# Will this change to a Trainium2 kernel pass its check?

The kernel runs 3 model parts in a row (dcn, ernie, nllbd) on the 8 cores of one Trainium2 chip. It is written with Tile and Bass and kept as a source tree under src/, which a build step joins into one file. The check builds it, runs it in the instruction-level simulator with the race detector on, and compares the outputs with a reference. The source before the change passes.

## The change

~~~diff
--- a/src/ernie/out.py
+++ b/src/ernie/out.py
@@ -1,4 +1,5 @@
 from src.common.matmul import accumulate
+from src.common.order import mark
 from src.common.shapes import BF16, F32, P
 def block(k, ex, b):
     nc, parts, mid, rows = k.nc, k.arena[f"ernie.d_all{b}"], k.arena[f"ernie.mid{b}"], k.arena[f"ernie.y{b}"]
@@ -7,7 +8,8 @@
     yT = k.tmp([P, 8, 2, 16], BF16, "yT")
     for odd in range(2):
         pick = lambda ap: ap.rearrange("p (c t two) -> p c t two", c=8, two=2)[:, :, :, odd]
-        nc.vector.tensor_add(yT[:, :, odd, :], pick(acc[:]), pick(mid[:]))
+        inst = nc.vector.tensor_add(yT[:, :, odd, :], pick(acc[:]), pick(mid[:]))
+    mark(k, f"out{b}", inst)
     yield
     ps = k.arena.bank("tp", [32, 8, P], BF16)
     for c in range(8):
--- a/src/ernie/plan.py
+++ b/src/ernie/plan.py
@@ -2,44 +2,48 @@
 from src.common.shapes import F32, P
 from src.common.stream import Load
 from src.ernie.config import BLOCKS, TOKENS
+START = ("nllbd.memory", "ernie.attn1", "tail1")
+ATTN = ("ernie.attn0", "ernie.attn1", "tail2")
+MIXED = ("ernie.attn0", "tail1", "tail2")
+MID = ("ernie.attn1", "tail2", "tail2")
+FFN = ("ernie.ffn0", "tail2", "tail3")
+OUT = ("ernie.ffn0", "tail3", "tail3")
 COLUMNS = [("ernie_g_a", 8), ("ernie_g_m", 8)]
 ROWS = []
 LOADS = [
-    Load("ernie.w_q", "ernie_w_q", (P, 8, 256), "dcn.cross1", "ernie.ffn0", after="c1"),
-    Load("ernie.w_k", "ernie_w_k", (P, 8, P), "dcn.cross1", "ernie.ffn0", after="c1"),
-    Load("ernie.w_v", "ernie_w_v", (P, 8, P), "dcn.cross1", "ernie.ffn0", after="c1"),
-    Load("ernie.w_o", "ernie_w_o", (P, 2, 1024), "dcn.cross1", "ernie.attn2", after="c1"),
-    Load("ernie.w_gate", "ernie_w_gate", (P, 8, 384), "ernie.attn0", "ernie.ffn2", after="qkv0"),
-    Load("ernie.w_up", "ernie_w_up", (P, 8, 384), "ernie.attn0", "ernie.ffn2", after="qkv0"),
-    Load("ernie.w_down", "ernie_w_down", (P, 3, 1024), "ernie.attn0", "ernie.ffn2", after="qkv0"),
+    Load("ernie.w_q", "ernie_w_q", (P, 8, 256), "dcn.cross1", "tail1", after="c1"),
+    Load("ernie.w_k", "ernie_w_k", (P, 8, P), "dcn.cross1", "tail1", after="c1"),
+    Load("ernie.w_v", "ernie_w_v", (P, 8, P), "dcn.cross1", "tail1", after="c1"),
+    Load("ernie.w_o", "ernie_w_o", (P, 2, 1024), "dcn.cross1", "tail2", after="c1"),
+    Load("ernie.w_gate", "ernie_w_gate", (P, 8, 384), "ernie.attn0", "tail3", after="qkv0"),
+    Load("ernie.w_up", "ernie_w_up", (P, 8, 384), "ernie.attn0", "tail3", after="qkv0"),
+    Load("ernie.w_down", "ernie_w_down", (P, 3, 1024), "ernie.attn0", "tail3", after="qkv0"),
 ]
-LAST = "ernie.out2"
-WOVEN = ("nllbd.memory", "ernie.attn0", "ernie.ffn0")
 BUFFERS = [b for load in LOADS for b in load.buffers()] + [
     Buf("ernie.angles", (P, 2, 6, 64), "start", "dcn.deep2"),
     *(Buf(f"ernie.angles{i}", (P, 6, 64, 2), "dcn.deep2", "dcn.deep2") for i in range(2)),
-    Buf("ernie.cos", (P, TOKENS), "dcn.deep2", "ernie.ffn0"),
-    Buf("ernie.sin", (P, TOKENS), "dcn.deep2", "ernie.ffn0"),
-    Buf("ernie.x", (P, 8, P), "dcn.hand", "ernie.mid2"),
-    Buf("ernie.kT", (P, TOKENS), "ernie.attn0", "ernie.attn2"),
-    Buf("ernie.v", (P, 6, P), "ernie.attn0", "ernie.attn2"),
+    Buf("ernie.cos", (P, TOKENS), "dcn.deep2", "tail1"),
+    Buf("ernie.sin", (P, TOKENS), "dcn.deep2", "tail1"),
+    Buf("ernie.x", (P, 8, P), "dcn.hand", "tail2"),
+    Buf("ernie.kT", (P, TOKENS), "nllbd.memory", "tail2"),
+    Buf("ernie.v", (P, 6, P), "nllbd.memory", "tail2"),
 ]
 for b in range(BLOCKS):
     BUFFERS += [
-        Buf(f"ernie.raw{b}", (P, 4, 256), WOVEN[b], WOVEN[b] if b == 2 else f"ernie.attn{b}"),
-        Buf(f"ernie.q{b}", (P, 2, 256), WOVEN[b], f"ernie.attn{b}"),
-        Buf(f"ernie.mix{b}", (P, 2, 256), f"ernie.attn{b}", f"ernie.attn{b}"),
-        *(Buf(f"ernie.probs{b}{h}", (P, 256 * b + 256), f"ernie.attn{b}", f"ernie.attn{b}") for h in range(2)),
-        *(Buf(f"ernie.probsT{b}{l}", (P, 2 * b + 2, 2, P), f"ernie.attn{b}", f"ernie.attn{b}") for l in range(2)),
-        Buf(f"ernie.in{b}", (P, 256), "dcn.hand", "ernie.ffn0"),
-        Buf(f"ernie.in_all{b}", (P, 8, 256), "dcn.hand", f"ernie.attn{b}"),
-        Buf(f"ernie.o_send{b}", (P, 8, 256), f"ernie.attn{b}", LAST if b else "ernie.ffn0"),
-        Buf(f"ernie.o_all{b}", (P, 8, 256), "dcn.hand", f"ernie.mid{b}"),
-        Buf(f"ernie.mid{b}", (P, 256), f"ernie.mid{b}", f"ernie.out{b}", F32),
-        Buf(f"ernie.h{b}", (P, 256), f"ernie.mid{b}", LAST),
-        Buf(f"ernie.h_all{b}", (P, 8, 256), "dcn.hand", f"ernie.ffn{b}"),
-        Buf(f"ernie.d_send{b}", (P, 8, 256), f"ernie.ffn{b}", LAST),
-        Buf(f"ernie.d_all{b}", (P, 8, 256), "dcn.hand", f"ernie.out{b}"),
-        Buf(f"ernie.y{b}", (32, 1024), f"ernie.out{b}", LAST),
+        Buf(f"ernie.in{b}", (P, 256), "dcn.hand", "tail1"),
+        Buf(f"ernie.in_all{b}", (P, 8, 256), "dcn.hand", START[b]),
+        Buf(f"ernie.raw{b}", (P, 4, 256), START[b], START[b]),
+        Buf(f"ernie.q{b}", (P, 2, 256), START[b], MIXED[b]),
+        *(Buf(f"ernie.probs{b}{h}", (P, 256 * b + 256), ATTN[b], MIXED[b]) for h in range(2)),
+        *(Buf(f"ernie.probsT{b}{l}", (P, 2 * b + 2, 2, P), ATTN[b], MIXED[b]) for l in range(2)),
+        Buf(f"ernie.mix{b}", (P, 2, 256), ATTN[b], MIXED[b]),
+        Buf(f"ernie.o_send{b}", (P, 8, 256), MIXED[b], FFN[b]),
+        Buf(f"ernie.o_all{b}", (P, 8, 256), "dcn.hand", MID[b]),
+        Buf(f"ernie.mid{b}", (P, 256), MID[b], OUT[b], F32),
+        Buf(f"ernie.h{b}", (P, 256), MID[b], "tail1" if b == 0 else "tail3"),
+        Buf(f"ernie.h_all{b}", (P, 8, 256), "dcn.hand", FFN[b]),
+        Buf(f"ernie.d_send{b}", (P, 8, 256), FFN[b], "tail2" if b == 0 else "tail3"),
+        Buf(f"ernie.d_all{b}", (P, 8, 256), "dcn.hand", OUT[b]),
+        Buf(f"ernie.y{b}", (32, 1024), OUT[b], "tail2" if b == 0 else "tail3"),
     ]
 
--- a/src/main.py
+++ b/src/main.py
@@ -19,7 +19,7 @@
 def tile_stack_dcn_ernie_nllbd_kernel(tc, ins, outs):
     last = ORDER[-1][-1]
     bufs = BUFFERS + consts.buffers(last)
-    bufs += Vectors.buffers("early", "start", "dcn.x", last) + Vectors.buffers("late", "ernie.attn1", "ernie.attn1", last)
+    bufs += Vectors.buffers("early", "start", "dcn.x", last) + Vectors.buffers("late", "ernie.attn1", "ernie.ffn0", last)
     with (
         tc.sbuf_pool(name="arena", bufs=1) as sbuf,
         tc.sbuf_pool(name="work", bufs=2) as work,
--- a/src/nllbd/flow.py
+++ b/src/nllbd/flow.py
@@ -1,18 +1,12 @@
 from src.nllbd import attn_out, cross_attn, ffn, out, self_attn
-def layer(k, ex, at):
-    at("nllbd.self")
+def layer(k, ex):
     yield from self_attn.mix(k, ex)
     yield
-    at("nllbd.self_out")
     yield from attn_out.add(k, ex, "o", "nllbd.mix_all", "nllbd.x", "nllbd.x1")
-    at("nllbd.cross")
     yield from cross_attn.mix(k, ex)
     yield
-    at("nllbd.cross_out")
     yield from attn_out.add(k, ex, "co", "nllbd.cmix_all", "nllbd.x1", "nllbd.x2")
-    at("nllbd.ffn")
     yield from ffn.partial(k, ex)
     yield
-    at("nllbd.out")
     yield from out.output(k, ex)
 
--- a/src/nllbd/plan.py
+++ b/src/nllbd/plan.py
@@ -8,38 +8,38 @@
 EARLY_COLUMNS = [("nllbd_b_ck", 1)]
 EARLY_ROWS = [[("nllbd_b_cv", 0)]]
 LOADS = [
-    Load("nllbd.mem", "nllbd_mem", (P, 3, 1024), "ernie.attn0", "ernie.attn0", after="qkv0"),
-    Load("nllbd.w_ck", "nllbd_w_ck", (P, 8, P), "ernie.attn0", "ernie.attn1", after="qkv0"),
-    Load("nllbd.w_cv", "nllbd_w_cv", (P, 8, P), "ernie.attn0", "ernie.attn1", after="qkv0"),
-    Load("nllbd.w_q", "nllbd_w_q", (P, 8, P), "ernie.attn0", "nllbd.self", after="qkv0"),
-    Load("nllbd.w_k", "nllbd_w_k", (P, 8, P), "ernie.attn0", "nllbd.self", after="qkv0"),
-    Load("nllbd.w_v", "nllbd_w_v", (P, 8, P), "ernie.attn0", "nllbd.self", after="qkv0"),
-    Load("nllbd.w_o", "nllbd_w_o", (P, 8, P), "ernie.attn0", "nllbd.self_out", after="qkv0"),
-    Load("nllbd.w_cq", "nllbd_w_cq", (P, 8, P), "ernie.attn0", "nllbd.cross", after="qkv0"),
-    Load("nllbd.w_co", "nllbd_w_co", (P, 8, P), "ernie.attn0", "nllbd.cross_out", after="qkv0"),
-    Load("nllbd.w_up", "nllbd_w_up", (P, 8, 512), "ernie.ffn0", "nllbd.ffn", after="ffn0"),
-    Load("nllbd.w_down", "nllbd_w_down", (P, 4, 1024), "ernie.ffn0", "nllbd.ffn", after="ffn0"),
+    Load("nllbd.mem", "nllbd_mem", (P, 3, 1024), "ernie.attn0", "ernie.ffn0", after="qkv0"),
+    Load("nllbd.w_ck", "nllbd_w_ck", (P, 8, P), "ernie.attn0", "ernie.ffn0", after="qkv0"),
+    Load("nllbd.w_cv", "nllbd_w_cv", (P, 8, P), "ernie.attn0", "ernie.ffn0", after="qkv0"),
+    Load("nllbd.w_q", "nllbd_w_q", (P, 8, P), "ernie.attn0", "tail2", after="qkv0"),
+    Load("nllbd.w_k", "nllbd_w_k", (P, 8, P), "ernie.attn0", "tail2", after="qkv0"),
+    Load("nllbd.w_v", "nllbd_w_v", (P, 8, P), "ernie.attn0", "tail2", after="qkv0"),
+    Load("nllbd.w_o", "nllbd_w_o", (P, 8, P), "ernie.attn0", "tail2", after="qkv0"),
+    Load("nllbd.w_cq", "nllbd_w_cq", (P, 8, P), "ernie.attn0", "tail3", after="qkv0"),
+    Load("nllbd.w_co", "nllbd_w_co", (P, 8, P), "ernie.attn0", "tail3", after="qkv0"),
+    Load("nllbd.w_up", "nllbd_w_up", (P, 8, 512), "ernie.out0", "tail3", after="out0"),
+    Load("nllbd.w_down", "nllbd_w_down", (P, 4, 1024), "ernie.out0", "tail3", after="out0"),
 ]
 BUFFERS = [b for load in LOADS for b in load.buffers()] + [
-    Buf("nllbd.memT", (P, 8, MEMORY), "nllbd.memory", "ernie.attn1"),
-    Buf("nllbd.kcT", (P, MEMORY), "nllbd.memory", "nllbd.cross"),
-    Buf("nllbd.vc", (P, 3, P), "nllbd.memory", "nllbd.cross"),
-    Buf("nllbd.x", (P, 1024), "dcn.hand", "nllbd.self_out"),
-    Buf("nllbd.q", (P, 2, N), "nllbd.memory", "nllbd.cross"),
-    Buf("nllbd.mix", (P, N), "nllbd.self", "nllbd.self_out"),
-    Buf("nllbd.mix_all", (P, 8, N), "dcn.hand", "nllbd.self_out"),
-    Buf("nllbd.o", (N, P), "nllbd.self_out", "nllbd.self_out"),
-    Buf("nllbd.o_all", (N, 8, P), "dcn.hand", "nllbd.self_out"),
-    Buf("nllbd.x1", (N, 1024), "nllbd.self_out", "nllbd.cross_out", F32),
-    Buf("nllbd.cmix", (P, N), "nllbd.cross", "nllbd.cross_out"),
-    Buf("nllbd.cmix_all", (P, 8, N), "dcn.hand", "nllbd.cross_out"),
-    Buf("nllbd.co", (N, P), "nllbd.cross_out", "nllbd.cross_out"),
-    Buf("nllbd.co_all", (N, 8, P), "dcn.hand", "nllbd.cross_out"),
-    Buf("nllbd.x2", (N, 1024), "nllbd.cross_out", "nllbd.out", F32),
-    Buf("nllbd.part", (N, 8, P), "nllbd.ffn", "nllbd.out"),
-    Buf("nllbd.part_all", (N, 8, P), "dcn.hand", "nllbd.out"),
-    Buf("nllbd.sum", (N, P), "nllbd.out", "nllbd.out", F32),
-    Buf("nllbd.sum_all", (N, 8, P), "dcn.hand", "nllbd.out", F32),
-    Buf("nllbd.y", (N, 1024), "nllbd.out", "nllbd.out"),
+    Buf("nllbd.memT", (P, 8, MEMORY), "ernie.attn1", "ernie.ffn0"),
+    Buf("nllbd.kcT", (P, MEMORY), "ernie.attn1", "tail3"),
+    Buf("nllbd.vc", (P, 3, P), "ernie.attn1", "tail3"),
+    Buf("nllbd.x", (P, 1024), "dcn.hand", "tail2"),
+    Buf("nllbd.q", (P, 2, N), "tail1", "tail3"),
+    Buf("nllbd.mix", (P, N), "tail1", "tail3"),
+    Buf("nllbd.mix_all", (P, 8, N), "dcn.hand", "tail2"),
+    Buf("nllbd.o", (N, P), "tail1", "tail3"),
+    Buf("nllbd.o_all", (N, 8, P), "dcn.hand", "tail2"),
+    Buf("nllbd.x1", (N, 1024), "tail1", "tail3", F32),
+    Buf("nllbd.cmix", (P, N), "tail2", "tail3"),
+    Buf("nllbd.cmix_all", (P, 8, N), "dcn.hand", "tail3"),
+    Buf("nllbd.co", (N, P), "tail2", "tail3"),
+    Buf("nllbd.co_all", (N, 8, P), "dcn.hand", "tail3"),
+    Buf("nllbd.x2", (N, 1024), "tail2", "tail3", F32),
+    Buf("nllbd.part", (N, 8, P), "tail3", "tail3"),
+    Buf("nllbd.part_all", (N, 8, P), "dcn.hand", "tail3"),
+    Buf("nllbd.sum", (N, P), "tail3", "tail3", F32),
+    Buf("nllbd.sum_all", (N, 8, P), "dcn.hand", "tail3", F32),
+    Buf("nllbd.y", (N, 1024), "tail3", "tail3"),
 ]
 
--- a/src/schedule.py
+++ b/src/schedule.py
@@ -11,10 +11,8 @@
 from src.nllbd import flow as nllbd
 from src.nllbd import memory
 ORDER = [
-    ("start", "dcn.x"), ("dcn.deep1",), ("dcn.deep2",), ("dcn.cross1",), ("dcn.out",), ("dcn.hand",), ("nllbd.memory",), ("ernie.attn0",),
-    ("ernie.attn1", "ernie.mid0"), ("ernie.ffn0", "ernie.mid1"),
-    ("ernie.attn2", "ernie.out0", "ernie.ffn1", "ernie.mid2", "ernie.out1", "ernie.ffn2", "ernie.out2", "nllbd.self", "nllbd.self_out",
-     "nllbd.cross", "nllbd.cross_out", "nllbd.ffn", "nllbd.out"),
+    ("start", "dcn.x"), ("dcn.deep1",), ("dcn.deep2",), ("dcn.cross1",), ("dcn.out",), ("dcn.hand",), ("nllbd.memory",),
+    ("ernie.attn0",), ("ernie.attn1",), ("ernie.ffn0", "ernie.out0"), ("tail1",), ("tail2",), ("tail3",),
 ]
 def _start(k):
     k.nc.scalar.preload_act_table_set("natural_log_exp_and_others")
@@ -66,23 +64,23 @@
         )
         _second_block(k, ex, w)
         _third_block(k, ex, w)
-        w.add(n=nllbd.layer(k, ex, at))
-        w.play("am am am aq aq A O")
+        w.add(n=nllbd.layer(k, ex))
+        w.play("A O")
         at("ernie.attn1")
         k.late.load(k.nc.sync)
-        w.play("q Q b m b M x b X b B T")
+        w.play("qq m xX Q mm bb f")
+        at("ernie.ffn0")
+        k.late.turn()
+        w.play("ff F M bbb pP")
+        at("ernie.out0")
         hand.gather(k, ex, 0)
-        k.late.turn()
-        w.play("f")
-        at("ernie.ffn0")
-        w.play("ff r fffF rr R y Y")
+        w.play("B T n rr n rr n R n cc n y n Y c n cc n C gg n")
         hand.gather(k, ex, 1)
-        w.play("pP")
+        w.play("u n u n U n gg n gg n zG n Z")
         hand.gather(k, ex, 2)
-        at("ernie.out0")
-        w.play("cc n g n c n n c n c n gg C n uu U g n g n n g n n G n Z n")
+        w.play("v n vv n v n s vv SV n")
         hand.gather(k, ex, 3)
-        w.play("s S n vv n v n v n vv V n h H N")
+        w.play("hH N")
         w.finish()
 def _second_block(k, ex, w):
     w.add(
~~~

## Review

The diff changes src/schedule.py: ORDER, the play strings and where at() is called. This look at the file before the change asks which points at() marks and how w.play maps letters to parts.

~~~text
$ cat -n src/schedule.py | sed -n '1,80p'
1	from src.common import consts
2	from src.common.exchange import opened
3	from src.common.fibers import Weave, run
4	from src.common.shapes import BF16
5	from src.dcn import cross, deep, hand
6	from src.dcn import out as dcn_out
7	from src.dcn import x as dcn_x
8	from src.ernie import attention, attn_out, ffn, mid, qkv, rope
9	from src.ernie import out as ernie_out
10	from src.ernie.config import BLOCKS
11	from src.nllbd import flow as nllbd
12	from src.nllbd import memory
13	ORDER = [
14	    ("start", "dcn.x"), ("dcn.deep1",), ("dcn.deep2",), ("dcn.cross1",), ("dcn.out",), ("dcn.hand",), ("nllbd.memory",), ("ernie.attn0",),
15	    ("ernie.attn1", "ernie.mid0"), ("ernie.ffn0", "ernie.mid1"),
16	    ("ernie.attn2", "ernie.out0", "ernie.ffn1", "ernie.mid2", "ernie.out1", "ernie.ffn2", "ernie.out2", "nllbd.self", "nllbd.self_out",
17	     "nllbd.cross", "nllbd.cross_out", "nllbd.ffn", "nllbd.out"),
18	]
19	def _start(k):
20	    k.nc.scalar.preload_act_table_set("natural_log_exp_and_others")
21	    k.stream.advance("start")
22	    dcn_x.load_die(k)
23	    k.vec.load(k.nc.scalar)
24	    rope.load(k)
25	    k.stream.advance("dcn.x")
26	    consts.build(k)
27	    dcn_x.load_own(k)
28	def _dcn(k, at):
29	    received = [k.arena[f"dcn.{n}"][:] for n in ("z_all", "part_all0", "part_all1")]
30	    with opened(k, len(received), received, dies_only=True) as ex:
31	        dcn_x.turn_die(k)
32	        k.vec.turn()
33	        cross.first(k, ex)
34	        at("dcn.deep1")
35	        deep.first(k)
36	        dcn_x.turn_own(k)
37	        deep.second(k, ex)
38	        rope.tables(k)
39	        cross.begin(k)
40	        dcn_out.gain(k)
41	        run(cross.second(k))
42	        at("dcn.cross1")
43	        for half in range(2):
44	            deep.reduce(k, half)
45	        return dcn_out.output(k, cross.third(k))
46	def _received(k):
47	    names = ["nllbd.x"] + [f"nllbd.{n}_all" for n in ("mix", "o", "cmix", "co", "part", "sum")]
48	    names += [f"ernie.{n}_all{b}" for n in ("in", "o", "h", "d") for b in range(BLOCKS)]
49	    return [k.arena[n][:] for n in names] + [t[:, :] for t in (*k.y0_all, *k.y1_all)]
50	def _layers(k, at, ss):
51	    k.y0_all = [k.nc.dram_tensor(f"y0_all{j}", [256, 1024], BF16) for j in range(hand.PIECES)]
52	    k.y1_all = [k.nc.dram_tensor(f"y1_all{b}", [256, 1024], BF16) for b in range(BLOCKS)]
53	    at("dcn.hand")
54	    with opened(k, len(_received(k)), _received(k)) as ex:
55	        hand.send(k, ex, ss)
56	        at("nllbd.memory")
57	        run(qkv.block(k, 0))
58	        at("ernie.attn0")
59	        w = Weave(
60	            m=memory.keys_values(k),
61	            a=attention.block(k, 0),
62	            o=attn_out.block(k, ex, 0),
63	            x=mid.block(k, ex, 0),
64	            f=ffn.block(k, ex, 0),
65	            p=ernie_out.block(k, ex, 0),
66	        )
67	        _second_block(k, ex, w)
68	        _third_block(k, ex, w)
69	        w.add(n=nllbd.layer(k, ex, at))
70	        w.play("am am am aq aq A O")
71	        at("ernie.attn1")
72	        k.late.load(k.nc.sync)
73	        w.play("q Q b m b M x b X b B T")
74	        hand.gather(k, ex, 0)
75	        k.late.turn()
76	        w.play("f")
77	        at("ernie.ffn0")
78	        w.play("ff r fffF rr R y Y")
79	        hand.gather(k, ex, 1)
80	        w.play("pP")
~~~

The marked points printed so far from the layers on are dcn.hand, nllbd.memory, ernie.attn0, ernie.attn1 and ernie.ffn0; letters m, a, o, x, f, p and n are mapped, and the second and third blocks are not shown yet. This look asks for the remaining play lines, the letters of those blocks, and the definition of at(), since the diff adds no at("tail1") in the hunks.

~~~text
$ cat -n src/schedule.py | sed -n '80,150p'
80	        w.play("pP")
81	        hand.gather(k, ex, 2)
82	        at("ernie.out0")
83	        w.play("cc n g n c n n c n c n gg C n uu U g n g n n g n n G n Z n")
84	        hand.gather(k, ex, 3)
85	        w.play("s S n vv n v n v n vv V n h H N")
86	        w.finish()
87	def _second_block(k, ex, w):
88	    w.add(
89	        q=qkv.block(k, 1),
90	        b=attention.block(k, 1),
91	        t=attn_out.block(k, ex, 1),
92	        y=mid.block(k, ex, 1),
93	        g=ffn.block(k, ex, 1),
94	        s=ernie_out.block(k, ex, 1),
95	    )
96	def _third_block(k, ex, w):
97	    w.add(
98	        r=qkv.block(k, 2),
99	        c=attention.block(k, 2),
100	        u=attn_out.block(k, ex, 2),
101	        z=mid.block(k, ex, 2),
102	        v=ffn.block(k, ex, 2),
103	        h=ernie_out.block(k, ex, 2),
104	    )
105	def run_all(k):
106	    at = lambda stage: k.stream.advance(stage)
107	    with k.tc.manual_schedule():
108	        _start(k)
109	        _layers(k, at, _dcn(k, at))
~~~

The printed lines gave the letters of blocks 1 and 2 and showed at() calling k.stream.advance, line 106; what advance does was not in them. The diff gives many ernie and nllbd Bufs the stages tail1, tail2 and tail3, so this look at the arena asks how first and last stages become addresses, and whether ORDER tuples share one index.

~~~text
$ cat -n src/common/arena.py | sed -n '1,80p'
1	from dataclasses import dataclass
2	from src.common.shapes import BANK, BF16, nbytes
3	ARENA_BYTES = 176 * 1024
4	RESTS = (4, 3, 2, 1, 0)
5	RINGS = {
6	    "acc": (0, 1, 2, 3),
7	    "rows": (4, 5, 0, 1),
8	    "score": (0, 1, 2, 3),
9	    "wide": (0, 2),
10	    "dense": (4, 5),
11	    "tp": (6, 7),
12	    "aux": (6, 7),
13	}
14	@dataclass(frozen=True)
15	class Buf:
16	    name: str
17	    shape: tuple
18	    first: str
19	    last: str
20	    dtype: object = BF16
21	    @property
22	    def size(self):
23	        return -(-nbytes(self.shape, self.dtype) // 32) * 32
24	def _slack(placed, lo, hi, first, last):
25	    slack = 99
26	    for o, size, f, l in placed:
27	        if o < hi and lo < o + size:
28	            gap = max(first - l, f - last)
29	            if gap <= 0:
30	                return None
31	            slack = min(slack, gap)
32	    return slack
33	def _place(bufs, at, limit, rest):
34	    placed, out = [], {}
35	    for b in bufs:
36	        first, last = at[b.first], at[b.last]
37	        assert first <= last, b
38	        spots = []
39	        for o in sorted({0} | {o + size for o, size, _, _ in placed}):
40	            slack = _slack(placed, o, o + b.size, first, last)
41	            if slack is not None:
42	                spots.append((o + b.size > limit, -min(slack, rest), o))
43	        out[b.name] = min(spots)[2]
44	        placed.append((out[b.name], b.size, first, last))
45	    return out, max(bufs, key=lambda b: out[b.name] + b.size)
46	def solve(bufs, order, limit=ARENA_BYTES, rounds=60):
47	    at = {s: i for i, stages in enumerate(order) for s in stages}
48	    for rest in RESTS:
49	        todo = sorted(bufs, key=lambda b: (-b.size, at[b.first], b.name))
50	        for _ in range(rounds):
51	            out, top = _place(todo, at, limit, rest)
52	            if out[top.name] + top.size <= limit:
53	                return out
54	            todo.remove(top)
55	            todo.insert(0, top)
56	    raise AssertionError(f"the arena is too small: {top.name} ends at {out[top.name] + top.size}")
57	class Arena:
58	    def __init__(self, sbuf, psum, bufs, order):
59	        self.sbuf, self.psum = sbuf, psum
60	        self.bufs = {b.name: b for b in bufs}
61	        self.offsets = solve(bufs, order)
62	        self.tiles, self.turn = {}, {}
63	    def __getitem__(self, name):
64	        if name not in self.tiles:
65	            b = self.bufs[name]
66	            self.tiles[name] = self.sbuf.tile(list(b.shape), b.dtype, offset=self.offsets[name], name=name.replace(".", "_"))
67	        return self.tiles[name]
68	    def bank(self, ring, shape, dtype):
69	        i = self.turn[ring] = self.turn.get(ring, -1) + 1
70	        starts = RINGS[ring]
71	        return self.psum.tile(list(shape), dtype, offset=starts[i % len(starts)] * BANK, name=f"{ring}{i}")
~~~

The at() call at line 106 of src/schedule.py goes to k.stream.advance, and src/ernie/plan.py takes Load from src.common.stream. This look asks what advance issues at a stage and what after="out0" or after="qkv0" adds to a load.

~~~text
$ cat -n src/common/stream.py | sed -n '1,70p'
1	from dataclasses import dataclass
2	from src.common.arena import Buf
3	from src.common.order import wait_for
4	RING = 16
5	@dataclass(frozen=True)
6	class Load:
7	    name: str
8	    source: str
9	    shape: tuple
10	    at: str
11	    last: str
12	    parts: int = 1
13	    after: str = ""
14	    first: int = 0
15	    def buffers(self):
16	        p, chunks, width = self.shape
17	        return [Buf(f"{self.name}.{i}", (p, chunks // self.parts, width), self.at, self.last) for i in range(self.parts)]
18	class Weight:
19	    def __init__(self, k, load):
20	        self.tiles = [k.arena[b.name] for b in load.buffers()]
21	        self.step = load.shape[1] // load.parts
22	    def __getitem__(self, at):
23	        rows, c, columns = at
24	        return self.tiles[c // self.step][rows, c % self.step, columns]
25	class Stream:
26	    def __init__(self, k, loads):
27	        self.k, self.loads, self.count = k, {x.name: x for x in loads}, 0
28	        self.ring = [k.tc.alloc_semaphore(f"stream{i}") for i in range(RING)]
29	    def weight(self, name):
30	        return Weight(self.k, self.loads[name])
31	    def advance(self, stage):
32	        for load in self.loads.values():
33	            if load.at == stage:
34	                self._issue(load)
35	    def _issue(self, load):
36	        k = self.k
37	        src = k.ins[load.source].rearrange("(c p) n -> p c n", p=load.shape[0])
38	        step = load.shape[1] // load.parts
39	        for i, buf in enumerate(load.buffers()):
40	            dst, sem = k.arena[buf.name], self.ring[self.count % RING]
41	            self.count += 1
42	            with k.tc.tile_critical(name=f"load_{self.count}", done={(sem, 16): [dst[:]]}) as section:
43	                k.nc.sync.dma_start(out=dst[:], in_=src[:, load.first + step * i : load.first + step * (i + 1), :]).then_inc(sem, 16)
44	            if load.after:
45	                wait_for(k, section, load.after)
~~~

The arena gives an address free to a later Buf when its first stage index exceeds the other's last, line 28, and lines 64 to 66 create the tile at first use; advance issues loads on nc.sync, and after adds wait_for. Which Buf, Load, mark or wait_for lines in src/dcn name stages, and does one outside the diff name a stage that the new ORDER drops?

~~~text
$ grep -rnE 'Buf\(|Load\(|mark\(|wait_for\(|"(ernie|nllbd)\.(mid|attn2|out|ffn[12]|self|cross|ffn)[a-z0-9_]*"|hand\.gather|\bturn\(|tail' src/dcn
src/dcn/cross.py:13:        mark(k, "z", k.nc.scalar.activation(out, split(acc[:]), ACT.Identity, bias=bias[:, q : q + 1]))
src/dcn/cross.py:26:        mark(k, "c1", nc.vector.tensor_mul(t[:], acc[:], x0[:, at]))
src/dcn/plan.py:7:    Load("dcn.w_c0", "dcn_w_c0", (P, 8, 256), "start", "dcn.deep1"),
src/dcn/plan.py:8:    Load("dcn.w_d1", "dcn_w_d1", (P, 8, 512), "dcn.x", "dcn.deep1", parts=2),
src/dcn/plan.py:9:    Load("dcn.w_d2", "dcn_w_d2", (P, 4, 1024), "dcn.x", "dcn.deep2"),
src/dcn/plan.py:10:    Load("dcn.w_c1", "dcn_w_c1", (P, 8, 1024), "dcn.x", "dcn.cross1", parts=2),
src/dcn/plan.py:11:    Load("dcn.w_c2", "dcn_w_c2", (P, 8, 1024), "dcn.deep1", "dcn.out", parts=2, after="z"),
src/dcn/plan.py:12:    Load("dcn.w_d3", "dcn_w_d3", (P, 8, 1024), "dcn.deep1", "dcn.out", parts=2),
src/dcn/plan.py:15:    Buf("dcn.x", (P, 1024), "start", "dcn.out"),
src/dcn/plan.py:16:    Buf("dcn.xT", (P, 8, P), "start", "dcn.cross1"),
src/dcn/plan.py:17:    Buf("dcn.z", (P, 4, 256), "dcn.deep1", "dcn.out"),
src/dcn/plan.py:18:    Buf("dcn.z_all", (P, 4, 256), "start", "dcn.cross1"),
src/dcn/plan.py:19:    *(Buf(f"dcn.x_die{b}", (P, 1024), "start", "dcn.x") for b in range(4)),
src/dcn/plan.py:20:    Buf("dcn.xT_die", (P, 8, 512), "dcn.x", "dcn.deep1"),
src/dcn/plan.py:21:    Buf("dcn.h1T", (P, 4, 512), "dcn.deep1", "dcn.deep2"),
src/dcn/plan.py:22:    Buf("dcn.part0", (P, 4, 512), "dcn.deep2", "dcn.out"),
src/dcn/plan.py:23:    Buf("dcn.part1", (P, 4, 512), "dcn.deep2", "dcn.out"),
src/dcn/plan.py:24:    Buf("dcn.part_all0", (P, 4, 512), "start", "dcn.out"),
src/dcn/plan.py:25:    Buf("dcn.part_all1", (P, 4, 512), "start", "dcn.out"),
src/dcn/plan.py:26:    Buf("dcn.h2T", (P, 8, P), "dcn.out", "dcn.out"),
src/dcn/plan.py:27:    Buf("dcn.x1", (P, 1024), "dcn.cross1", "dcn.cross1", F32),
src/dcn/plan.py:28:    Buf("dcn.x2", (P, 1024), "dcn.cross1", "dcn.out", F32),
src/dcn/plan.py:29:    Buf("dcn.x3", (P, 1024), "dcn.out", "dcn.out", F32),
src/dcn/plan.py:30:    Buf("dcn.gain", (P, 1024), "dcn.cross1", "dcn.out"),
src/dcn/plan.py:31:    Buf("dcn.x1T", (P, 8, P), "dcn.cross1", "dcn.cross1"),
src/dcn/plan.py:32:    Buf("dcn.normed", (P, 1024), "dcn.hand", "dcn.hand"),
src/dcn/plan.py:33:    Buf("dcn.sum", (P, 512), "dcn.out", "dcn.out", F32),
src/dcn/plan.py:34:    *(Buf(f"dcn.c1{n}", (P, 512), "dcn.cross1", "dcn.cross1", F32) for n in range(2)),
src/dcn/plan.py:35:    *(Buf(f"dcn.c2{n}", (P, 512), "dcn.out", "dcn.out", F32) for n in range(2)),
src/dcn/plan.py:36:    *(Buf(f"dcn.x2b{n}", (P, 512), "dcn.cross1", "dcn.cross1") for n in range(2)),
src/dcn/plan.py:37:    *(Buf(f"dcn.x2T{n}", (P, 4, P), "dcn.cross1", "dcn.cross1") for n in range(2)),
src/dcn/plan.py:38:    *(Buf(f"dcn.xn{n}", (P, 512), "dcn.out", "dcn.out", F32) for n in range(2)),
src/dcn/plan.py:39:    Buf("dcn.junk", (P, 512), "dcn.out", "dcn.out"),
src/dcn/plan.py:40:    Buf("dcn.y", (P, 1024), "dcn.out", "ernie.out0"),
~~~

The diff adds mark(k, "out0") in src/ernie/out.py and loads with after="out0"; this look asks where src/common defines mark and wait_for.

~~~text
$ grep -rnE 'def |mark|marks|Buf\(|wait_ge|then_inc|wait_for|tile_critical|arena\[' src/common
src/common/fibers.py:2:    def __init__(self, **fibers):
src/common/fibers.py:4:    def add(self, **fibers):
src/common/fibers.py:7:    def play(self, pattern):
src/common/fibers.py:16:    def finish(self):
src/common/fibers.py:19:def run(*fibers):
src/common/arena.py:22:    def size(self):
src/common/arena.py:24:def _slack(placed, lo, hi, first, last):
src/common/arena.py:33:def _place(bufs, at, limit, rest):
src/common/arena.py:46:def solve(bufs, order, limit=ARENA_BYTES, rounds=60):
src/common/arena.py:58:    def __init__(self, sbuf, psum, bufs, order):
src/common/arena.py:63:    def __getitem__(self, name):
src/common/arena.py:68:    def bank(self, ring, shape, dtype):
src/common/stream.py:3:from src.common.order import wait_for
src/common/stream.py:15:    def buffers(self):
src/common/stream.py:17:        return [Buf(f"{self.name}.{i}", (p, chunks // self.parts, width), self.at, self.last) for i in range(self.parts)]
src/common/stream.py:19:    def __init__(self, k, load):
src/common/stream.py:20:        self.tiles = [k.arena[b.name] for b in load.buffers()]
src/common/stream.py:22:    def __getitem__(self, at):
src/common/stream.py:26:    def __init__(self, k, loads):
src/common/stream.py:29:    def weight(self, name):
src/common/stream.py:31:    def advance(self, stage):
src/common/stream.py:35:    def _issue(self, load):
src/common/stream.py:40:            dst, sem = k.arena[buf.name], self.ring[self.count % RING]
src/common/stream.py:42:            with k.tc.tile_critical(name=f"load_{self.count}", done={(sem, 16): [dst[:]]}) as section:
src/common/stream.py:43:                k.nc.sync.dma_start(out=dst[:], in_=src[:, load.first + step * i : load.first + step * (i + 1), :]).then_inc(sem, 16)
src/common/stream.py:45:                wait_for(k, section, load.after)
src/common/order.py:3:def mark(k, name, inst):
src/common/order.py:4:    k.marks[name] = inst.ins
src/common/order.py:5:def wait_for(k, section, name):
src/common/order.py:6:    k.tc.add_manual_dep(section, k.marks[name].name, SYNC, reason=f"after {name}")
src/common/project.py:3:def opened(k, rows, biases):
src/common/project.py:9:def project(k, xT, w, rows, chunks, biases):
src/common/evac.py:1:def copy(k, dst, src):
src/common/consts.py:6:def buffers(last):
src/common/consts.py:8:        Buf("ident", (P, P), "start", last),
src/common/consts.py:9:        Buf("ones", (P, P), "start", last),
src/common/consts.py:10:        Buf("mask", (P, P), "start", last),
src/common/consts.py:11:        Buf("rot", (P, P), "start", last),
src/common/consts.py:12:        Buf("sel", (P, SELECTORS, P), "start", last),
src/common/consts.py:13:        Buf("heads", (P, 2), "start", last, F32),
(86 lines in all)
~~~

All stages of src/dcn/plan.py exist in the new ORDER; its line 40 ends dcn.y at ernie.out0, which fell in the last group of the old ORDER but stands before tail1 now. Where does hand.send or hand.gather, whose four calls the diff moves, read dcn.y?

~~~text
$ cat -n src/dcn/hand.py | sed -n '1,60p'
1	from src.common.matmul import turn_chunks
2	from src.common.norms import inverse_root
3	from src.common.shapes import ALU, F32, P
4	from src.common.store import store_rows
5	from src.ernie.config import BLOCKS, EPS
6	PIECES = 4
7	def send(k, ex, ss):
8	    nc, y, scale = k.nc, k.arena["dcn.y"], k.tmp([P, 1], F32, "rstd")
9	    inverse_root(k, scale[:], ss[:, :1], 1.0 / 1024, EPS)
10	    hn = k.arena["dcn.normed"]
11	    nc.vector.tensor_scalar(out=hn[:], in0=y[:], scalar1=scale[:], scalar2=None, op0=ALU.mult)
12	    ps = turn_chunks(k, hn, P, 8)
13	    gain = k.vec.column("ernie_g_a").unsqueeze(2).to_broadcast([P, 8, 32])
14	    for b in range(BLOCKS):
15	        at = slice(32 * (b + 1), 32 * (b + 2))
16	        h = k.arena[f"ernie.in{b}"]
17	        nc.vector.tensor_mul(h[:].rearrange("p (c t) -> p c t", c=8), ps[:, :, at], gain)
18	        ex.gather(k.arena[f"ernie.in_all{b}"][:], h[:])
19	    ps = turn_chunks(k, y, P, 8)
20	    nc.scalar.copy(k.arena["ernie.x"][:], ps[:])
21	def gather(k, ex, j):
22	    ex.gather(k.y0_all[j][:, :], k.arena["dcn.y"][32 * j : 32 * (j + 1), :], "R q f -> S (R q) f")
23	    store_rows(k, k.outs[0], k.y0_all[j], j)
~~~

gather reads 32 rows of dcn.y at line 22, and the diff moves gathers 0, 1 and 2 past at("ernie.out0"), where gather 3 already stood. Under the new ORDER, lines 28 and 29 of src/common/arena.py let tail1 to tail3 tiles take its bytes. What does Tile do when a tile is created over a live one and the older is read afterwards?

~~~text
$ grep -rnE 'overlap|released|use.after|stale|deadlock' docs
(library or docs, not printed)
~~~

That grep did not show what a late read of dcn.y meets; it pointed to docs/trainium-docs/programming-models/02-tile.md, line 36, on waits for reused bytes. Which lines of that page say how tiles placed by offset, as line 66 of src/common/arena.py does, wait for each other or become invalid?

~~~text
$ grep -rnE 'offset=|same bytes|bytes of|older tile|Pool reuse|dead|overlap' docs/trainium-docs/programming-models/02-tile.md
(library or docs, not printed)
~~~

Of tiles placed by offset the page says, line 48, that the first write of one is held back for the last use of those that were written there before it. Line 62 says that the compile fails at a single instruction whose source and target are different tiles sharing bytes. A tail tile over dcn.y would then wait for hand.gather(3). Does ex.gather in src/common/exchange.py declare its read of dcn.y?

~~~text
$ cat -n src/common/exchange.py | sed -n '1,80p'
1	from contextlib import contextmanager
2	import concourse.bass as bass
3	from concourse import mybir
4	from concourse.replica_groups import get_cc_xor_peer_info
5	from src.common.shapes import GROUP
6	GATHER = "R p f -> S p R f"
7	SCATTER = "R p S f -> S p R f"
8	DIE = 4
9	MASKS = (0x000F, 0x00F0, 0x0F00, 0xF000)
10	ARMS = 256
11	LATEST = 4
12	class Exchange:
13	    def __init__(self, k, cc):
14	        self.k, self.cc, self.free, self.reading = k, cc, list(cc.sems), []
15	    def _semaphores(self):
16	        self.settle(LATEST)
17	        return self.free.pop(0), self.free.pop(0)
18	    def settle(self, keep=0):
19	        while len(self.reading) > keep:
20	            sem, inc, src = self.reading.pop(0)
21	            self.cc.wait_inc(sem, inc, acquire_for_writing=[src], block_collective=True)
22	    def _send(self, dst, src, **how):
23	        sem, read = self._semaphores()
24	        inc = self.cc.remote_dma_broadcast_einops(dst, src, remote_sem=sem, local_sem=read, **how)
25	        self.reading.append((read, self.k.nc.gpsimd.remote_dma_broadcast_local_sem_inc, src))
26	        self.cc.wait_inc(sem, inc, acquire=[dst])
27	    def gather(self, dst, src, pattern=GATHER, **sizes):
28	        self._send(dst, src, repeat=pattern, **({"sizes": sizes} if sizes else {}))
29	    def scatter(self, dst, src, pattern=SCATTER, **sizes):
30	        self._send(dst, src, rearrange=pattern, **({"sizes": sizes} if sizes else {}))
31	    def _to_die(self, dst, part, src):
32	        sem, read = self._semaphores()
33	        for arm in self.k.tc.SwitchCoreId([mybir.EngineType.Pool], n=ARMS):
34	            me, transfers = arm.logical % DIE, []
35	            for mate in range(DIE):
36	                peer = get_cc_xor_peer_info(arm.logical, me ^ mate, node_id_4=arm.node_id_4)
37	                to = bass.Dst(dst[:, me, :], rid=peer.peer_routing_id, pnc=peer.peer_pid, write_sem=sem.sem)
38	                transfers.append(bass.RemoteDMATransfer(dma_engine_mask=MASKS[mate], src=part(mate), dst=to))
39	            self.cc.remote_dma_fused(transfers, local_sem=read)
40	        self.reading.append((read, 16, src[:]))
41	        self.cc.wait_inc(sem, 16, acquire=[dst[:]])
42	    def die_scatter(self, dst, src):
43	        self._to_die(dst, lambda mate: src[:, mate, :], src)
44	    def die_gather(self, dst, src):
45	        self._to_die(dst, lambda mate: src[:], src)
46	@contextmanager
47	def opened(k, transfers, outs, dies_only=False):
48	    with k.tc.collective(replica_groups=GROUP, sems=2 * transfers, shared_outs=outs, alternate_barrier_sems=dies_only) as cc:
49	        ex = Exchange(k, cc)
50	        yield ex
51	        ex.settle()
~~~

To weigh whether a tail tile can fall on the bytes of dcn.y, this look asks for MEMORY and the yields and exchanges of src/nllbd, which the nllbd fibre n plays between the gathers.

~~~text
$ grep -rnE '^N = |^MEMORY|^TOKENS|^SELECTORS|yield|ex\.(gather|scatter|send|reduce|all|to)|arena\["nllbd\.(part|y|x1|x2|sum|o|co|mix|cmix)"?|^def ' src/nllbd
src/nllbd/cross_attn.py:5:def mix(k, ex):
src/nllbd/cross_attn.py:7:    yield from norm.turned(k, hT, k.arena["nllbd.x1"], "c")
src/nllbd/cross_attn.py:8:    yield
src/nllbd/cross_attn.py:10:    yield
src/nllbd/cross_attn.py:12:    yield from attend(k, k.arena["nllbd.cmix"], k.arena["nllbd.kcT"][:], [vc[:, r, :] for r in range(3)], P, causal=False)
src/nllbd/cross_attn.py:13:    ex.gather(k.arena["nllbd.cmix_all"][:], k.arena["nllbd.cmix"][:])
src/nllbd/norm.py:5:def turned(k, hT, x, which):
src/nllbd/norm.py:9:    yield
src/nllbd/norm.py:20:def queries(k, hT, weight, bias):
src/nllbd/config.py:2:MEMORY = 384
src/nllbd/flow.py:2:def layer(k, ex, at):
src/nllbd/flow.py:4:    yield from self_attn.mix(k, ex)
src/nllbd/flow.py:5:    yield
src/nllbd/flow.py:7:    yield from attn_out.add(k, ex, "o", "nllbd.mix_all", "nllbd.x", "nllbd.x1")
src/nllbd/flow.py:9:    yield from cross_attn.mix(k, ex)
src/nllbd/flow.py:10:    yield
src/nllbd/flow.py:12:    yield from attn_out.add(k, ex, "co", "nllbd.cmix_all", "nllbd.x1", "nllbd.x2")
src/nllbd/flow.py:14:    yield from ffn.partial(k, ex)
src/nllbd/flow.py:15:    yield
src/nllbd/flow.py:17:    yield from out.output(k, ex)
src/nllbd/memory.py:5:def keys_values(k):
src/nllbd/memory.py:10:        yield
src/nllbd/memory.py:14:    yield
src/nllbd/self_attn.py:7:def mix(k, ex):
src/nllbd/self_attn.py:10:    yield from norm.turned(k, hT, k.arena["nllbd.x"][:ROWS, :], "a")
src/nllbd/self_attn.py:11:    yield
src/nllbd/self_attn.py:22:    yield
src/nllbd/self_attn.py:23:    yield from attend(k, k.arena["nllbd.mix"], kT[:], [v[:]], ROWS, causal=True)
src/nllbd/self_attn.py:24:    ex.gather(k.arena["nllbd.mix_all"][:], k.arena["nllbd.mix"][:])
src/nllbd/ffn.py:7:def partial(k, ex):
src/nllbd/ffn.py:10:    yield from norm.turned(k, hT, k.arena["nllbd.x2"], "m")
src/nllbd/ffn.py:11:    yield
src/nllbd/ffn.py:19:    yield
src/nllbd/ffn.py:20:    out = k.arena["nllbd.part"]
src/nllbd/ffn.py:25:    ex.scatter(k.arena["nllbd.part_all"][:], out[:])
src/nllbd/attn_out.py:4:def add(k, ex, name, mixed, x, out):
src/nllbd/attn_out.py:10:    ex.gather(y_all[:], y[:])
src/nllbd/attn_out.py:11:    yield
src/nllbd/attend.py:6:def attend(k, out, kT, values, tile, causal):
src/nllbd/attend.py:19:    yield
(47 lines in all)
~~~

_send issues through the collective, records the source for acquire_for_writing, lines 22 to 26, and before each send settles the oldest until LATEST are left, line 16; N and SELECTORS were not shown. What are SELECTORS, N, TOKENS and the Vectors buffers?

~~~text
$ grep -rnE 'SELECTORS =|TOKENS =|\bN\b.*=|^ *(ROWS|N|P|BLOCKS).* = [0-9]|def buffers|Buf\(f?"?\{|Buf\(f?"vec|f"\{name\}|COLUMNS|config import' src
src/main.py:15:EARLY_COLUMNS = dcn_plan.COLUMNS + ernie_plan.COLUMNS + nllbd_plan.EARLY_COLUMNS
src/main.py:29:        k.vec = Vectors(k, "early", EARLY_COLUMNS, EARLY_ROWS)
src/main.py:30:        k.late = Vectors(k, "late", nllbd_plan.COLUMNS, nllbd_plan.ROWS)
src/ernie/config.py:2:BLOCKS = 3
src/ernie/config.py:4:TOKENS = BLOCKS * BLOCK
src/ernie/plan.py:4:from src.ernie.config import BLOCKS, TOKENS
src/ernie/plan.py:5:COLUMNS = [("ernie_g_a", 8), ("ernie_g_m", 8)]
src/ernie/mid.py:4:from src.ernie.config import EPS
src/ernie/attention.py:5:from src.ernie.config import HEADS, SCALE
src/ernie/attn_out.py:3:from src.ernie.config import HEADS
src/nllbd/cross_attn.py:4:from src.nllbd.config import ROWS
src/nllbd/norm.py:4:from src.nllbd.config import EPS, ROWS
src/nllbd/config.py:1:ROWS = 96
src/nllbd/plan.py:4:from src.nllbd.config import MEMORY, ROWS as N
src/nllbd/plan.py:5:COLUMNS = [(f"nllbd_{v}_{n}", 8) for n in "acm" for v in "gb"]
src/nllbd/plan.py:6:COLUMNS += [("nllbd_b_q", 1), ("nllbd_b_k", 1), ("nllbd_b_cq", 1), ("nllbd_b_up", 4)]
src/nllbd/plan.py:8:EARLY_COLUMNS = [("nllbd_b_ck", 1)]
src/nllbd/memory.py:4:from src.nllbd.config import MEMORY
src/nllbd/self_attn.py:6:from src.nllbd.config import ROWS
src/nllbd/ffn.py:6:from src.nllbd.config import ROWS
src/nllbd/attn_out.py:3:from src.nllbd.config import ROWS
src/nllbd/attend.py:5:from src.nllbd.config import HEADS, ROWS, SCALE
src/nllbd/out.py:3:from src.nllbd.config import ROWS
src/schedule.py:10:from src.ernie.config import BLOCKS
src/dcn/hand.py:5:from src.ernie.config import BLOCKS, EPS
src/dcn/hand.py:6:PIECES = 4
src/dcn/plan.py:4:COLUMNS = [("dcn_b_c0", 2), ("dcn_b_d1", 4), ("dcn_b_d2", 8)]
src/dcn/out.py:5:from src.dcn.config import EPS
src/common/stream.py:15:    def buffers(self):
src/common/stream.py:17:        return [Buf(f"{self.name}.{i}", (p, chunks // self.parts, width), self.at, self.last) for i in range(self.parts)]
src/common/consts.py:4:SELECTORS = 16
src/common/consts.py:6:def buffers(last):
src/common/vectors.py:3:COLUMNS = 64
src/common/vectors.py:10:        assert n <= COLUMNS
src/common/vectors.py:16:    def buffers(name, first, turned, last):
src/common/vectors.py:18:            Buf(f"{name}.columns", (P, COLUMNS), turned, last, F32),
src/common/vectors.py:19:            Buf(f"{name}.packed", (P, P), first, turned),
src/common/vectors.py:20:            Buf(f"{name}.rows", (P, 1024), first, last),
src/common/shapes.py:2:P = 128
~~~

SELECTORS is 16, N is 96 and BLOCKS is 3; the value of BLOCK behind TOKENS was not in those lines, so sums with it are estimates. Open hazards: the exact offset chosen beside dcn.y, fibre step counts, and the stage ends of the other tiles. The hazard of most weight is the lifetime of dcn.y. What does the check give?

## Verdict

1. The change splits the last ORDER group into ernie.out0 (sharing an index with ernie.ffn0), tail1, tail2 and tail3, and moves the hand.gather calls. 2. src/dcn/plan.py:40 still ends dcn.y at ernie.out0. Before, that stage was in the last group, so under src/common/arena.py:24-32 no later Buf could take its bytes. 3. Now a Buf first used in tail1 to tail3 has a positive gap and may take them. Yet src/dcn/hand.py:22 reads dcn.y in gathers 1, 2 and 3, which the diff plays after tail work; gather 3 follows "SV n". 4. Whether a tail tile lands there: mem, w_ck, w_cv, memT and others end with dcn.y, and nllbd.w_up and w_down add 16384 bytes per partition from ernie.out0, so the arena is likely near its 180224 bytes and tail tiles likely must reuse bytes freed then. The solver's exact offset was not worked out; this stays open and is weighed as likely. 5. For tiles placed by offset, Tile holds the first write of one back for the last use of those that were written there before it, so the outcome is not a race: the tail tile waits for gather 3. src/common/exchange.py:22-26 sends through the one collective, and gather 3 follows sends that depend on tail tiles, which likely closes a cycle. 6. mark out0 is set in the first step of p, played before at("ernie.out0"), so that wait has its instruction if "pP" runs it. Fibre step counts and other tiles' stage ends were not closed. The result is likely a deadlock.

Forecast: deadlock.

## The check

~~~text
tile_stack_dcn_ernie_nllbd.py: 45 modules, 1248 lines
E   concourse.bass_interp.DeadlockException: Deadlock detected!
E   Tile ernie_raw2_2132 (needed by I-2151, InstTensorCopy from src/ernie/qkv.py:16) is waiting for a slot of tag 'offset=23360 bytes=2048 bufs=1 align_bytes=32' of pool 'arena' (bufs=1); all of that tag's slots are held by dcn_y_1335.
E   If the tiles on a line above must be live at the same time, raise bufs= for their tag or give some of them another tag.
E   If tiles on the same bytes must be live at the same time, give one of them other bytes, for example with offset= or a larger ring window.
Core 0 deadlocked waiting for tile slot ernie_raw2_2132 (space=SB, bytes=262144, tag=Some("offset=23360 bytes=2048 bufs=1 align_bytes=32_arena_95")) in I-2151
(cores stuck: [0]; every core's waits and its program are in check.log)
1 failed
~~~

## Finding the cause

The check named ernie_raw2 waiting at offset 23360 for the 2048 bytes held by dcn_y. That confirms the lifetime hazard. The open question is whether, with dcn.y kept until tail3, the solver still fits the arena and the check finds no second fault.

The message says that ernie_raw2, needed by the InstTensorCopy of src/ernie/qkv.py:16, waits for the bytes at offset 23360 held by dcn_y. src/dcn/plan.py:40 ends dcn.y at ernie.out0. The change to ORDER in src/schedule.py moved that stage from the last group to the one before tail1, and START[2] lets raw2 begin in tail1, so the gap in src/common/arena.py:28 is 1 and both tiles get the same bytes. But src/dcn/hand.py:22 reads dcn.y in every gather, and the new play strings put "rr" of block 2 before hand.gather(k, ex, 1), with gathers 2 and 3 later still. The first write of raw2 must wait for those reads, which come after it in the order of issue, and the scheduler stops.

~~~diff
--- a/src/dcn/plan.py
+++ b/src/dcn/plan.py
@@ -37,6 +37,6 @@
     *(Buf(f"dcn.x2T{n}", (P, 4, P), "dcn.cross1", "dcn.cross1") for n in range(2)),
     *(Buf(f"dcn.xn{n}", (P, 512), "dcn.out", "dcn.out", F32) for n in range(2)),
     Buf("dcn.junk", (P, 512), "dcn.out", "dcn.out"),
-    Buf("dcn.y", (P, 1024), "dcn.out", "ernie.out0"),
+    Buf("dcn.y", (P, 1024), "dcn.out", "tail3"),
 ]
 
~~~

The arena likely still fits, since dcn.y adds 2048 bytes per partition only after the fullest stage. No tile of the tail stages can share its bytes, so the wait of ernie_raw2 goes away, and the check likely passes.

~~~text
tile_stack_dcn_ernie_nllbd.py: 45 modules, 1248 lines
Relative error of output 0 in the simulator: 3.261e-03
Relative error of output 1 in the simulator: 4.745e-03
Relative error of output 2 in the simulator: 5.923e-03
1 passed
~~~

## Why

src/dcn/plan.py:40 ended dcn.y at ernie.out0. The new ORDER put that stage one group before tail1, where ernie.raw2 begins, so src/common/arena.py:28 allowed raw2 on its bytes. Yet src/dcn/hand.py:22 reads dcn.y in every gather, and the new play strings put "rr", the steps of qkv.block(k, 2), before gathers 1, 2 and 3. The build stopped in Tile's scheduler: ernie_raw2, needed by the copy of src/ernie/qkv.py:16, waited for the bytes at offset 23360 held by dcn_y. With only the last stage of dcn.y changed, to tail3, the check passed.

In these runs the kernel passed where dcn.y's last stage lay in the final group of ORDER, and failed where it lay in an earlier group, with raw2 on its bytes and gathers of dcn.y issued after raw2's first write.

Read before the verdict: src/schedule.py:1-80, src/schedule.py:80-150, src/common/arena.py:1-80, src/common/stream.py:1-70, src/dcn/hand.py:1-60, src/common/exchange.py:1-80.
